# Will this change to a Trainium2 kernel pass its check?

The kernel runs 3 model parts in a row (w2v, aftf, olmo1) on the 8 cores of one Trainium2 chip. It is written with Tile and Bass and kept as a source tree under src/, which a build step joins into one file. The check builds it, runs it in the instruction-level simulator with the race detector on, and compares the outputs with a reference. The source before the change passes.

## The change

~~~diff
--- a/src/common/norm.py
+++ b/src/common/norm.py
@@ -15,7 +15,8 @@
         for i in range(self.pair):
             for h in range(2):
                 nc.vector.bn_stats(stats[:, i, h, :], x[:, i, h * (D // 2) : (h + 1) * (D // 2)])
-            nc.vector.bn_aggr(mv[:, i, :], stats[:, i].rearrange("p h s -> p (h s)"))
+            last = nc.vector.bn_aggr(mv[:, i, :], stats[:, i].rearrange("p h s -> p (h s)"))
+        self.last = last
         inverse_std(self.env, rstd[:], mv[:, :, 1], eps)
         return [(mv[:, i, 0:1], rstd[:, i : i + 1]) for i in range(self.pair)]
 class FeatureNorm:
--- a/src/schedule.py
+++ b/src/schedule.py
@@ -109,6 +109,7 @@
     env.links.scatter([(lands.mix1[:], mix[:])], "R p (S a) -> S p R a")
     rest.step(4)
     o = aftf_own.Own(env, a.over(), x, aftf.w_o, lands.mix1)
+    warm(env, 4, 1.2)
     env.stream.more(2, o.project())
     def finish_rest():
         rest.run()
@@ -120,6 +121,7 @@
     flat = "p k t -> p (k t)"
     env.links.gather([(lands.h2[:].rearrange("p r k t -> p r (k t)"), o.h[:].rearrange(flat))], "R p f -> S p R f")
     finish_rest()
+    warm(env, 4, 3.0)
     m = SharedMlp(env, o.space.over(), aftf, lands.h2, env.cols["aftf_b_mup"])
     env.stream.more(3, m.up(0))
     for i in range(1, aftf_config.HID_TILES):
@@ -127,10 +129,12 @@
     for i in range(KT):
         m.down(i)
     m.send(lands.share)
+    warm(env, 2, 4.5)
     y1 = env.hold.tile([P, KT, 64], BF16, "y1")
     env.stream.more(1, m.add_up(lands.share, o.z, y1))
     space = env.arena.space("work")
     entry.norm_gather(env, space, y1, lands.unit)
+    warm(env, 5, 5.5)
     h = entry.apply_gain(env, space, lands.unit)
     held = {}
     def send_y1():
@@ -140,9 +144,9 @@
         held["sent"] = output.send_rows(env, space, y, lands.y0)
     def load_residual():
         held["res"] = finish.residual(env, space, lands.y1)
-        env.nc.sync.dma_start(env.outs[1][:, :], lands.y1)
     hid = glu.hidden(env, space, olmo1.glu, h, {0: lambda _: send_y1(), 1: lambda _: send_y0(), 2: env.stream.resume, 4: lambda _: load_residual()})
     env.links.store(held["sent"], [(env.outs[0][:, :], lands.y0)])
+    env.nc.sync.dma_start(env.outs[1][:, :], lands.y1)
     return space, hid, held["res"]
 def last_part(env, weights, lands, state):
     space, hid, res = state
--- a/src/w2v/attend.py
+++ b/src/w2v/attend.py
@@ -7,10 +7,10 @@
 from src.w2v.mixing import Mixing
 from src.w2v.qkv import Heads, Projection
 PROJECT = [
-    *(("T", 0), ("T", 1), ("N", 1), ("N", 2), ("Q", 0, 0), ("K", 0, 0), ("V", 0, 0), ("T", 2), ("T", 3), ("N", 3), ("T", 4), ("N", 4)),
-    *(("Q", 0, 1), ("K", 0, 1), ("T", 5), ("V", 0, 1), ("T", 6), ("M", 2), ("Q", 1, 0), ("M", 2), ("K", 1, 0), ("T", 7), ("M", 2)),
-    *(("V", 1, 0), ("T", 8), ("M", 2), ("R", 0, 0), ("T", 9), ("M", 2), ("M", 2), ("Q", 1, 1), ("M", 2), ("M", 2), ("K", 1, 1), ("M", 2), ("M", 2)),
-    ("V", 1, 1),
+    *(("T", 0), ("T", 1), ("C", 1), ("C", 2), ("N", 1), ("W", 0.8), ("Q", 0, 0), ("K", 0, 0), ("V", 0, 0), ("W", 0.8), ("T", 2), ("T", 3)),
+    *(("C", 3), ("N", 2), ("W", 0.8), ("T", 4), ("C", 4), ("L",), ("N", 3), ("N", 4), ("Q", 0, 1), ("K", 0, 1), ("T", 5), ("V", 0, 1), ("T", 6)),
+    *(("M", 2), ("Q", 1, 0), ("M", 2), ("K", 1, 0), ("T", 7), ("M", 2), ("V", 1, 0), ("T", 8), ("M", 2), ("R", 0, 0), ("T", 9), ("M", 2)),
+    *(("M", 2), ("Q", 1, 1), ("M", 2), ("M", 2), ("K", 1, 1), ("M", 2), ("M", 2), ("V", 1, 1)),
 ]
 MIX_FIRST = [
     *(("E", 0, 0, 0), ("R", 0, 1), ("E", 0, 0, 1), ("M", 2), ("E", 0, 0, 2), ("M", 2), ("E", 0, 0, 3), ("M", 2), ("E", 0, 0, 4), ("M", 2)),
@@ -30,10 +30,10 @@
     entry.load(0, 2)
     env.stream.fill(1)
     entry.load(2, 5)
-    env.stream.fill(8)
     heads = Heads(env, work)
     proj = Projection(env, ring, weights.qkv, entry.h, heads)
     proj.load()
+    entry.statistics(0)
     entry.norm(0)
     proj.fold()
     more_loads()
@@ -45,7 +45,10 @@
             kind, *at = name
             steps[kind](*at)
     steps = {
+        "C": entry.statistics,
         "N": entry.norm,
+        "W": lambda us: warm(env, 7, us),
+        "L": lambda: env.stream.resume(entry.stats.last),
         "T": entry.turn,
         "Q": lambda s, c: proj.queries_or_keys(0, s, c),
         "K": lambda s, c: proj.queries_or_keys(1, s, c),
@@ -59,7 +62,6 @@
     for name in PROJECT:
         step(name)
     weights.qkv.done()
-    env.stream.fill(16)
     for name in MIX_FIRST:
         step(name)
     mixing.more_banks()
--- a/src/w2v/entry.py
+++ b/src/w2v/entry.py
@@ -7,15 +7,18 @@
         self.env = env
         self.x = [space.tile([P, 2, D], BF16, f"x_rows{i}") for i in range(TILES // 2)]
         self.h = space.tile([P, KT, TOKENS], BF16, "h_all")
-        self.stats = RowStats(env, space, 2, 3)
+        self.stats, self.columns = RowStats(env, space, 2, 3), {}
         self.turned = env.arena.banks((0, 1), [P, KT, P], BF16, "turned")
     def load(self, first, last):
         x = self.env.ins["w2v_x"][:, :].rearrange("(i t p) d -> i p t d", p=P, t=2)
         for i, tile in list(enumerate(self.x))[first:last]:
             fetch(self.env, self.env.tc.alloc_semaphore(f"x_rows{i}"), tile, [(tile[:], x[i])])
+    def statistics(self, pair):
+        self.columns[2 * pair], self.columns[2 * pair + 1] = self.stats(self.x[pair], EPS)
+        return self.stats.last
     def norm(self, pair):
-        for i, (mean, rstd) in enumerate(self.stats(self.x[pair], EPS)):
-            x = self.x[pair][:, i, :]
+        for t in (2 * pair, 2 * pair + 1):
+            x, (mean, rstd) = self.x[pair][:, t % 2, :], self.columns.pop(t)
             self.env.nc.vector.tensor_scalar(x, x, mean, rstd, ALU.subtract, ALU.mult)
     def turn(self, t):
         nc, x, ps = self.env.nc, self.x[t // 2][:, t % 2, :], self.turned()
~~~

## Review

The diff calls env.stream.resume with entry.stats.last, drops two env.stream.fill calls, and adds warm calls in src/schedule.py and src/w2v/attend.py. Where are resume, fill, more, warm and RowStats defined, and which lines of src/ use them?

~~~text
$ grep -rnE 'def (resume|fill|more|warm)\b|stream\.(resume|fill|more)|warm\(|import.*warm|RowStats|class Stream' src
src/schedule.py:20:from src.common.warm import warm
src/schedule.py:75:    warm(env, 4, 3.0)
src/schedule.py:102:    env.stream.more(3, f.last)
src/schedule.py:112:    env.stream.more(2, o.project())
src/schedule.py:124:    env.stream.more(3, m.up(0))
src/schedule.py:131:    env.stream.more(1, m.add_up(lands.share, o.z, y1))
src/schedule.py:144:    hid = glu.hidden(env, space, olmo1.glu, h, {0: lambda _: send_y1(), 1: lambda _: send_y0(), 2: env.stream.resume, 4: lambda _: load_residual()})
src/common/norm.py:6:class RowStats:
src/common/norm.py:44:            warm()
src/common/warm.py:2:def warm(env, bank, us):
src/common/stream.py:22:class Stream:
src/common/stream.py:31:    def fill(self, upto):
src/common/stream.py:49:    def more(self, count, gate):
src/common/stream.py:53:    def resume(self, gate):
src/w2v/own.py:7:from src.common.warm import warm
src/w2v/own.py:41:    fn.mean(lambda: warm(env, 4, 0.8))
src/w2v/own.py:43:    warm(env, 4, 1.3)
src/w2v/attend.py:3:from src.common.warm import warm
src/w2v/attend.py:29:    warm(env, 7, 4.5)
src/w2v/attend.py:31:    env.stream.fill(1)
src/w2v/attend.py:33:    env.stream.fill(8)
src/w2v/attend.py:62:    env.stream.fill(16)
src/w2v/entry.py:2:from src.common.norm import RowStats
src/w2v/entry.py:10:        self.stats = RowStats(env, space, 2, 3)
~~~

The grep placed Stream at src/common/stream.py:22 with fill at 31, more at 49 and resume at 53, and fill is called at src/w2v/attend.py:31, 33 and 62. What do fill, more and resume do with the gate, the pending loads and the ring slots, and does resume(entry.stats.last) replace fill(8) and fill(16)?

~~~text
$ cat -n src/common/stream.py | sed -n '1,75p'
1	from concourse import mybir
2	from src.common.arena import SLOTS
3	from src.common.base import BF16, P
4	WAIT = mybir.DependencyInfo(mybir.DependencyClass.Sync, mybir.DependencyReason.DATA)
5	SLOT = 4096
6	class Block:
7	    def __init__(self, stream, srcs):
8	        self.stream, self.srcs, self.views, self.over = stream, srcs, None, False
9	        assert all(s.shape[0] == P for s in srcs) and sum(s.shape[1] * s.shape[2] for s in srcs) <= SLOT
10	    @property
11	    def view(self):
12	        (one,) = self.views
13	        return one
14	    def done(self):
15	        self.stream.release(self)
16	def fetch(env, sem, tile, transfers, queue=None, behind=None):
17	    with env.tc.tile_critical(name="fetch", done={(sem, 16 * len(transfers)): [tile]}):
18	        if behind is not None:
19	            env.tc.add_manual_dep(env.tc.active_crit_inst, behind.ins.name, WAIT, reason="gate of the stream")
20	        for dst, src in transfers:
21	            (queue or env.nc.sync).dma_start(dst, src).then_inc(sem, 16)
22	class Stream:
23	    def __init__(self, env, slots):
24	        self.env, self.slots, self.blocks, self.loaded, self.freed = env, slots, [], 0, 0
25	        self.sems = [env.tc.alloc_semaphore(f"slot{i}") for i in range(SLOTS)]
26	        self.gate, self.paused = None, False
27	    def plan(self, loads):
28	        new = [Block(self, src if isinstance(src, list) else [src]) for src in loads]
29	        self.blocks += new
30	        return new
31	    def fill(self, upto):
32	        while self.loaded < min(upto, len(self.blocks)):
33	            block = self.blocks[self.loaded]
34	            slot, at, block.views = self.slots(), 0, []
35	            for src in block.srcs:
36	                _, k, n = src.shape
37	                block.views.append(slot[:, at : at + k * n].rearrange("p (k n) -> p k n", k=k))
38	                at += k * n
39	            fetch(self.env, self.sems[self.loaded % SLOTS], slot, list(zip(block.views, block.srcs)), behind=self.gate)
40	            self.loaded += 1
41	    def release(self, block):
42	        block.over = True
43	        while self.freed < len(self.blocks) and self.blocks[self.freed].over:
44	            self.freed += 1
45	        if not self.paused:
46	            self.fill(self.freed + SLOTS)
47	    def pause(self):
48	        self.paused = True
49	    def more(self, count, gate):
50	        self.gate = gate
51	        assert self.loaded + count <= self.freed + SLOTS
52	        self.fill(self.loaded + count)
53	    def resume(self, gate):
54	        self.paused, self.gate = False, gate
55	        self.fill(self.freed + SLOTS)
56	def row_tiles(w):
57	    return w[:, :].rearrange("(k p) n -> p k n", p=P)
58	def row_runs(w):
59	    return w[:, :].rearrange("(p k) n -> p k n", p=P)
~~~

stream.py:8-55 showed that resume sets a lasting gate and fills up to freed + SLOTS, and that block.views stays None until fill reaches a block. Where does src/w2v/attend.py use weights.qkv and proj.load, and in which order do the diff's steps stand relative to the fill at L?

~~~text
$ cat -n src/w2v/attend.py | sed -n '1,80p'
1	from src.common import tables
2	from src.common.base import BF16, CORES, P
3	from src.common.warm import warm
4	from src.w2v.config import OWN
5	from src.w2v.entry import Entry
6	from src.w2v.maxima import Maxima
7	from src.w2v.mixing import Mixing
8	from src.w2v.qkv import Heads, Projection
9	PROJECT = [
10	    *(("T", 0), ("T", 1), ("N", 1), ("N", 2), ("Q", 0, 0), ("K", 0, 0), ("V", 0, 0), ("T", 2), ("T", 3), ("N", 3), ("T", 4), ("N", 4)),
11	    *(("Q", 0, 1), ("K", 0, 1), ("T", 5), ("V", 0, 1), ("T", 6), ("M", 2), ("Q", 1, 0), ("M", 2), ("K", 1, 0), ("T", 7), ("M", 2)),
12	    *(("V", 1, 0), ("T", 8), ("M", 2), ("R", 0, 0), ("T", 9), ("M", 2), ("M", 2), ("Q", 1, 1), ("M", 2), ("M", 2), ("K", 1, 1), ("M", 2), ("M", 2)),
13	    ("V", 1, 1),
14	]
15	MIX_FIRST = [
16	    *(("E", 0, 0, 0), ("R", 0, 1), ("E", 0, 0, 1), ("M", 2), ("E", 0, 0, 2), ("M", 2), ("E", 0, 0, 3), ("M", 2), ("E", 0, 0, 4), ("M", 2)),
17	    *(("E", 0, 1, 0), ("M", 2), ("S", 0, 0), ("E", 0, 1, 1), ("M", 2), ("F", 0, 0), ("S", 0, 1), ("R", 1, 0)),
18	    *(("E", 0, 1, 2), ("M", 2), ("F", 0, 1), ("E", 0, 1, 3), ("M", 2), ("E", 0, 1, 4), ("M", 2), ("M", 2), ("S", 0, 2)),
19	]
20	MIX_SECOND = [
21	    *(("E", 1, 0, 0), ("F", 0, 2), ("S", 0, 3), ("E", 1, 0, 1), ("R", 1, 1), ("F", 0, 3), ("S", 0, 4), ("E", 1, 0, 2), ("F", 0, 4)),
22	    *(("E", 1, 0, 3), ("E", 1, 0, 4), ("E", 1, 1, 0), ("S", 1, 0), ("E", 1, 1, 1), ("F", 1, 0), ("S", 1, 1), ("E", 1, 1, 2), ("F", 1, 1)),
23	    *(("E", 1, 1, 3), ("E", 1, 1, 4), ("S", 1, 2), ("S", 1, 3), ("F", 1, 2), ("S", 1, 4), ("F", 1, 3), ("F", 1, 4)),
24	]
25	def attend(env, more_loads, weights, own):
26	    tables.switch(env, tables.LOGEXP)
27	    work, ring = env.arena.space("work"), env.arena.space("ring", skip=env.arena.base_of_slot(8))
28	    entry = Entry(env, ring)
29	    warm(env, 7, 4.5)
30	    entry.load(0, 2)
31	    env.stream.fill(1)
32	    entry.load(2, 5)
33	    env.stream.fill(8)
34	    heads = Heads(env, work)
35	    proj = Projection(env, ring, weights.qkv, entry.h, heads)
36	    proj.load()
37	    entry.norm(0)
38	    proj.fold()
39	    more_loads()
40	    mix = work.tile([P, CORES, OWN], BF16, "mix")
41	    maxima = Maxima(env, work, heads)
42	    mixing = Mixing(env, work, heads, proj.bias[:, 2:3], mix)
43	    def step(*names):
44	        for name in names:
45	            kind, *at = name
46	            steps[kind](*at)
47	    steps = {
48	        "N": entry.norm,
49	        "T": entry.turn,
50	        "Q": lambda s, c: proj.queries_or_keys(0, s, c),
51	        "K": lambda s, c: proj.queries_or_keys(1, s, c),
52	        "V": proj.values,
53	        "M": maxima.step,
54	        "R": maxima.rows,
55	        "E": mixing.exponentials,
56	        "S": mixing.sums,
57	        "F": mixing.turn,
58	    }
59	    for name in PROJECT:
60	        step(name)
61	    weights.qkv.done()
62	    env.stream.fill(16)
63	    for name in MIX_FIRST:
64	        step(name)
65	    mixing.more_banks()
66	    for name in MIX_SECOND:
67	        step(name)
68	    env.links.scatter([(own[:], mix[:])], "R p S a -> S p R a")
~~~

The stream lines read so far leave SLOTS, the banks and the arena unread, and the warm calls take bank numbers 4, 7, 2 and 5. Where does src/ set SLOTS, hand out banks, pause the stream, and use done?

~~~text
$ grep -rnE 'SLOTS|banks\(|\.bank\(|\.plan\(|\.pause\(|\.done\(\)|matmul_bank|psum' src
src/olmo1/finish.py:14:    ps = env.arena.bank(4 + t, [P, OUT], F32, "share_ps")
src/olmo1/glu.py:7:    banks = [arena.banks((2 * side, 2 * side + 1), [P, TOKENS], F32, f"glu_ps{side}") for side in range(2)]
src/olmo1/glu.py:19:            blocks[i - 1].done()
src/olmo1/glu.py:20:            blocks[i].done()
src/olmo1/glu.py:26:        ps = env.arena.bank(4 * (1 - t % 2) + c, [P, BANK], F32, "down_ps")
src/schedule.py:9:from src.common.arena import SLOTS, Arena
src/schedule.py:36:        env.stream = Stream(env, env.arena.space("ring").turns(SLOTS, [P, SLOT], BF16, "slot"))
src/schedule.py:81:        ups = arena.banks(banks, [P, cols.stop - cols.start], F32, "w2v_up_ps")
src/schedule.py:86:    env.stream.pause()
src/common/norm.py:30:        self.stat = lambda what: env.arena.bank(bank, [P, self.n], F32, f"{name}_{what}")
src/common/warm.py:5:    ps = env.arena.bank(bank, [P, BANK], F32, "warm_ps")
src/common/arena.py:5:SLOTS = 16
src/common/arena.py:6:ZONES = dict(hold=11 * KIB, lands=24 * KIB + 512, work=44 * KIB, ring=SLOTS * SLOT_BYTES)
src/common/arena.py:14:        self.psum = stack.enter_context(tc.psum_pool(name="banks", bufs=1))
src/common/arena.py:28:        return self.psum.tile(shape, dtype, name=name, offset=number * BANK_BYTES)
src/common/arena.py:29:    def banks(self, numbers, shape, dtype, name):
src/common/arena.py:30:        return Turns(lambda i: self.bank(numbers[i % len(numbers)], shape, dtype, name))
src/common/stream.py:2:from src.common.arena import SLOTS
src/common/stream.py:25:        self.sems = [env.tc.alloc_semaphore(f"slot{i}") for i in range(SLOTS)]
src/common/stream.py:39:            fetch(self.env, self.sems[self.loaded % SLOTS], slot, list(zip(block.views, block.srcs)), behind=self.gate)
src/common/stream.py:46:            self.fill(self.freed + SLOTS)
src/common/stream.py:51:        assert self.loaded + count <= self.freed + SLOTS
src/common/stream.py:55:        self.fill(self.freed + SLOTS)
src/common/mlp.py:46:            self.blocks[2 * j].done()
src/common/mlp.py:47:            self.blocks[2 * j + 1].done()
src/common/project.py:6:        self.held = [env.arena.bank(b, [P, self.per, n], F32, f"{name}{i}") for i, b in enumerate(numbers)]
src/common/rows.py:4:    ps = env.arena.bank(bank, [tokens, KT, P], BF16, f"{name}_ps")
src/common/rows.py:11:    ps = env.arena.bank(bank, [P, KT, tokens], BF16, f"{name}_ps")
src/common/columns.py:21:        ps = env.arena.bank(bank, [P, total], BF16, f"turn_{group}")
src/aftf/near.py:22:            ps = self.env.arena.bank(3 + r % 2, [P, TILES, P], BF16, "near_turn")
src/aftf/mlp.py:8:        self.ups = env.arena.banks((2, 3), [P, TOKENS], F32, "aftf_up_ps")
src/aftf/mlp.py:9:        self.downs = env.arena.banks((4, 2, 3), [P, TOKENS], F32, "aftf_down_ps")
src/aftf/mlp.py:16:            self.weights.up.done()
src/aftf/mlp.py:26:            self.weights.down.done()
src/aftf/mlp.py:31:        nc, ps = self.env.nc, self.env.arena.bank(4, [P, KT, OWN], F32, "aftf_sum_ps")
src/aftf/own.py:28:            block.done()
src/aftf/features.py:12:        ps = self.env.arena.bank(bank, [P, TOKENS], F32, f"aftf_proj{j}")
src/aftf/features.py:31:        self.weights.kvq.done()
src/aftf/features.py:33:        ps = self.env.arena.bank(bank, [P, TILES, P], BF16, f"{name}_turn")
src/aftf/features.py:42:        acc = self.env.arena.bank(bank, [P, TOKENS], F32, f"{name}_ps")
(56 lines in all)
~~~

attend.py:27-28 put Entry in the ring from base_of_slot(8), line 33 filled to 8 before PROJECT, and after it done() at line 61 fills to freed + SLOTS ahead of fill(16) at line 62. The grep showed SLOTS is 16, one pause at src/schedule.py:86, and Stream made at src/schedule.py:36. Where in schedule.py do pause and attend stand?

~~~text
$ cat -n src/schedule.py | sed -n '24,103p'
24	from src.w2v import config as w2v_config
25	from src.w2v import loads as w2v_loads
26	from src.w2v import output, own
27	from src.w2v.attend import attend
28	from src.w2v.config import FULL, NEXT, OWN, REST
29	def run(tc, ins, outs):
30	    with ExitStack() as st:
31	        env = Env(tc, tc.nc, ins, outs)
32	        env.arena = Arena(st, tc)
33	        env.hold = env.arena.space("hold")
34	        st.enter_context(tc.manual_schedule(engines={ENG.PE, ENG.SP, ENG.Activation, ENG.DVE}))
35	        env.consts, env.cols = Consts(env), Columns()
36	        env.stream = Stream(env, env.arena.space("ring").turns(SLOTS, [P, SLOT], BF16, "slot"))
37	        plan = env.stream.plan
38	        weights = (
39	            w2v_loads.Weights(plan(w2v_loads.loads(ins))),
40	            aftf_loads.Weights(plan(aftf_loads.loads(ins))),
41	            olmo1_loads.Weights(plan(olmo1_loads.loads(ins))),
42	        )
43	        lands = FirstLands(env)
44	        with session(env, lands, 3):
45	            state = first_part(env, weights, lands)
46	        lands = SecondLands(env)
47	        with session(env, lands, 5):
48	            state = second_part(env, weights, lands, state)
49	        lands = LastLands(env)
50	        with session(env, lands, 4):
51	            last_part(env, weights[2], lands, state)
52	def first_part(env, weights, lands):
53	    arena, (w2v, aftf, _) = env.arena, weights
54	    side = arena.space("lands", skip=12 * 1024)
55	    held = {}
56	    def more_loads():
57	        env.cols.load(env, env.hold, 6, "w2v", w2v_config.VECTORS, env.nc.gpsimd)
58	        env.cols.load(env, env.hold, 7, "rest", aftf_config.VECTORS + olmo1_config.VECTORS, env.nc.gpsimd)
59	        held["near"] = Near(env, side)
60	        held["rows"] = own.load_rows(env, side)
61	    attend(env, more_loads, w2v, lands.mix)
62	    env.cols.turn(env, "w2v")
63	    env.cols.turn(env, "rest")
64	    near = held["near"]
65	    near.exponentials()
66	    tail = arena.space("work")
67	    z = tail.tile([P, KT, OWN], F32, "w2v_z")
68	    h2 = tail.tile([P, KT, OWN], BF16, "w2v_h2")
69	    y = env.hold.tile([P, KT, OWN], BF16, "y0")
70	    every = slice(0, OWN)
71	    hids = {c.stop: tail.turns(4, [P, c.stop - c.start], BF16, f"w2v_hid{c.start}_{c.stop}") for c in (NEXT, REST)}
72	    scratch = tail.over()
73	    zb = scratch.tile([P, KT, OWN], BF16, "w2v_zb")
74	    res = own.residual(env, scratch, *held["rows"])
75	    warm(env, 4, 3.0)
76	    own.out_project(env, w2v.w_o, lands.mix, res, z, zb)
77	    wide_hids = scratch.turns(4, [P, OWN], BF16, "w2v_hid")
78	    own.norm(env, scratch, z, zb, h2)
79	    acc = Accumulators(env, (5, 6, 7), OWN, "w2v_acc")
80	    def mlp(js, cols, hid, banks, release):
81	        ups = arena.banks(banks, [P, cols.stop - cols.start], F32, "w2v_up_ps")
82	        return Pass(env, w2v.mlp, h2[:, :, cols], env.cols["w2v_b_up"], acc, ups, hid, js, cols, release)
83	    mlp(range(0, FULL), every, wide_hids, (0, 1, 2), True).run()
84	    own.add_bias(env, z)
85	    mlp(range(FULL, 8), NEXT, hids[NEXT.stop], (0, 1, 2), False).run()
86	    env.stream.pause()
87	    rest = mlp(range(FULL, 8), REST, hids[REST.stop], (0, 1), True)
88	    output.add_up(env, acc, z, y, NEXT)
89	    x, a = y[:, :, NEXT], tail.over()
90	    load = tables.switch(env, tables.LOGEXP)
91	    norm = aftf_own.first_norm(env, a, x)
92	    h = a.tile([P, KT, 64], BF16, "aftf_h")
93	    mix = a.tile([P, aftf_config.TOKENS], BF16, "aftf_mix")
94	    norm.mean()
95	    norm.variance(load, then=tables.GELU)
96	    aftf_own.gather_norm(env, norm, h, lands.h1)
97	    rest.step(4)
98	    near.turn()
99	    rest.step(6)
100	    f = Features(env, a.over(), aftf, lands.h1, near.turned)
101	    f.keys()
102	    env.stream.more(3, f.last)
103	    f.values()
~~~

The grep showed src/common/arena.py:5-6 with SLOTS 16 and the ring zone, and arena.py:14 and 28 with bank tiles at bank times BANK_BYTES in one psum pool. What does the arena do when a ring slot or a bank is claimed while an older tile at the same offset still has readers to come, and what does skip do?

~~~text
$ cat -n src/common/arena.py | sed -n '1,70p'
1	from math import prod
2	from concourse import mybir
3	from src.common.base import KIB
4	SLOT_BYTES = 8 * KIB
5	SLOTS = 16
6	ZONES = dict(hold=11 * KIB, lands=24 * KIB + 512, work=44 * KIB, ring=SLOTS * SLOT_BYTES)
7	LIMIT = 207 * KIB + 768
8	ALIGN = 32
9	BANK_BYTES = 2 * KIB
10	class Arena:
11	    def __init__(self, stack, tc):
12	        assert sum(ZONES.values()) <= LIMIT, sum(ZONES.values())
13	        self.sbuf = stack.enter_context(tc.sbuf_pool(name="arena", bufs=1))
14	        self.psum = stack.enter_context(tc.psum_pool(name="banks", bufs=1))
15	        self.base, at = {}, 0
16	        for name, size in ZONES.items():
17	            self.base[name] = at
18	            at += size
19	    @staticmethod
20	    def base_of_slot(n):
21	        return n * SLOT_BYTES
22	    def space(self, zone, skip=0, size=None):
23	        end = self.base[zone] + (ZONES[zone] if size is None else skip + size)
24	        assert end <= self.base[zone] + ZONES[zone]
25	        return Space(self, zone, self.base[zone] + skip, end)
26	    def bank(self, number, shape, dtype, name):
27	        assert number * BANK_BYTES + prod(shape[1:]) * mybir.dt.size(dtype) <= 8 * BANK_BYTES
28	        return self.psum.tile(shape, dtype, name=name, offset=number * BANK_BYTES)
29	    def banks(self, numbers, shape, dtype, name):
30	        return Turns(lambda i: self.bank(numbers[i % len(numbers)], shape, dtype, name))
31	class Turns:
32	    def __init__(self, make):
33	        self.make, self.count = make, 0
34	    def __call__(self):
35	        self.count += 1
36	        return self.make(self.count - 1)
37	class Space:
38	    def __init__(self, arena, zone, at, end):
39	        self.arena, self.zone, self.at, self.end = arena, zone, at, end
40	    def _take(self, shape, dtype):
41	        at, size = self.at, prod(shape[1:]) * mybir.dt.size(dtype)
42	        self.at += -(-size // ALIGN) * ALIGN
43	        assert self.at <= self.end, f"{self.zone}: {self.at - self.end} bytes too many"
44	        return at
45	    def tile(self, shape, dtype, name):
46	        return self.arena.sbuf.tile(shape, dtype, name=name, offset=self._take(shape, dtype))
47	    def turns(self, n, shape, dtype, name):
48	        places = [self._take(shape, dtype) for _ in range(n)]
49	        return Turns(lambda i: self.arena.sbuf.tile(shape, dtype, name=name, offset=places[i % n]))
50	    def over(self):
51	        return Space(self.arena, self.zone, self.at, self.end)
~~~

schedule.py:86 is the sole pause and follows attend at line 61, and arena.py:21-49 places tiles at fixed offsets, so slot 8 starts where attend.py:27 starts Entry. Those lines did not show the allocation rule on overlap. What sizes and uses do Projection and its qkv block have, and who reads entry.h after L?

~~~text
$ cat -n src/w2v/qkv.py | sed -n '1,80p'
1	from src.common.base import ACT, ALU, BANK, BF16, F32, KT, P
2	from src.common.stream import fetch
3	from src.w2v.config import CHUNKS, E, HEADS, SEG_TILES, TILES, TOKENS
4	class Heads:
5	    def __init__(self, env, space):
6	        nc = env.nc
7	        self.q = space.tile([P, HEADS, TOKENS], BF16, "q_heads")
8	        self.k = space.tile([P, HEADS, TOKENS], BF16, "k_heads")
9	        self.v = space.tile([P, TILES, HEADS, E + 1], BF16, "v_heads")
10	        for h in range(HEADS):
11	            other = self.other(h)
12	            nc.vector.memset(self.q[other, h, :], 0.0)
13	            nc.vector.memset(self.k[other, h, :], 0.0)
14	            nc.gpsimd.memset(self.k[other.start : other.start + 1, h, :], 1.0)
15	        nc.vector.memset(self.v[:, :, :, E : E + 1], 1.0)
16	    @staticmethod
17	    def own(h):
18	        return slice(E * h, E * h + E)
19	    @staticmethod
20	    def other(h):
21	        return slice(E * (1 - h), E * (1 - h) + E)
22	class Projection:
23	    def __init__(self, env, space, block, h, heads):
24	        self.env, self.h, self.heads, self.block = env, h, heads, block
25	        self.w = [space.tile([P, KT, P], BF16, f"qkv_gained{j}") for j in range(3)]
26	        self.bias = env.hold.tile([P, 3], F32, "qkv_bias")
27	        self.ps = env.arena.banks((2, 3), [P, BANK], F32, "qk_ps")
28	        self.vps = env.arena.banks((4,), [P, BANK // P, P], F32, "v_ps")
29	    def load(self):
30	        env = self.env
31	        self.gain, self.shift = (env.hold.tile([P, KT], BF16, f"norm_{n}") for n in "gb")
32	        self.rows = env.hold.tile([3, P], BF16, "qkv_bias_rows")
33	        order = "(p k) -> p k"
34	        for tile, name in ((self.gain, "w2v_g_a"), (self.shift, "w2v_b_a")):
35	            fetch(env, env.tc.alloc_semaphore(name), tile, [(tile[:], env.ins[name][:].rearrange(order, p=P))], env.nc.scalar)
36	        biases = [(self.rows[j : j + 1, :], env.ins[f"w2v_b_{n}"][:].unsqueeze(0)) for j, n in enumerate("qkv")]
37	        fetch(env, env.tc.alloc_semaphore("w2v_b_qkv"), self.rows, biases, env.nc.scalar)
38	    def fold(self):
39	        env, nc, g, shift = self.env, self.env.nc, self.gain[:], self.shift
40	        own = env.hold.tile([P, 3], F32, "qkv_own_bias")
41	        turned = env.arena.bank(5, [P, 4], BF16, "bias_turn")
42	        nc.tensor.transpose(turned[:, 0:3], self.rows[:], env.consts.identity[0:3, 0:3])
43	        nc.vector.tensor_copy(own[:], turned[:, 0:3])
44	        ps = env.arena.bank(5, [P, 3], F32, "bias_ps")
45	        for j, w in enumerate(self.block.views):
46	            for k in range(KT):
47	                nc.tensor.matmul(ps[:, j : j + 1], w[:, k, :], shift[:, k : k + 1], start=k == 0, stop=k == KT - 1)
48	        for j, w in enumerate(self.block.views):
49	            eng = nc.gpsimd if j else nc.vector
50	            eng.tensor_tensor(self.w[j][:], w, g.unsqueeze(2).broadcast_to([P, KT, P]), ALU.mult)
51	        nc.vector.tensor_tensor(self.bias[:], ps[:], own[:], ALU.add)
52	    def queries_or_keys(self, j, s, c):
53	        nc, heads, ps = self.env.nc, self.heads, self.ps()
54	        first, last = (s * SEG_TILES + t for t in CHUNKS[c])
55	        at, n, dst = first * P, (last - first) * P, (heads.q, heads.k)[j]
56	        for k in range(KT):
57	            nc.tensor.matmul(ps[:, :n], self.w[j][:, k, :], self.h[:, k, at : at + n], start=k == 0, stop=k == KT - 1)
58	        for hd in range(HEADS):
59	            own = heads.own(hd)
60	            nc.scalar.activation(dst[own, hd, at : at + n], ps[own, :n], ACT.Identity, bias=self.bias[own, j : j + 1])
61	    def values(self, s, c):
62	        nc, heads, ps = self.env.nc, self.heads, self.vps()
63	        first, last = (s * SEG_TILES + t for t in CHUNKS[c])
64	        for t in range(first, last):
65	            for k in range(KT):
66	                nc.tensor.matmul(ps[:, t - first, :], self.h[:, k, t * P : (t + 1) * P], self.w[2][:, k, :], start=k == 0, stop=k == KT - 1)
67	        src = ps[:, : last - first, :].rearrange("p t (h e) -> p t h e", h=HEADS)
68	        nc.scalar.copy(heads.v[:, first:last, :, 0:E], src)
~~~

Entry's five x_rows tiles, h_all and the stats tiles are claimed from the ring at slot 8, and the fill at L would claim slots in the same part of the ring. Those lines did not show what Tile does on such a claim. Where does lib/concourse treat a tile claimed over a live tile, release of the older one, or a later use?

~~~text
$ grep -rnE 'overlap|released|already freed|use.after|stale|deadlock|Deadlock|cycle' lib/concourse/tile.py
(library or docs, not printed)
~~~

qkv.py:57 and 66 read entry.h and w tiles of the ring after L, and the grep in lib/concourse/tile.py did not show the claim rule. What do the docs say happens when a tile is claimed at an offset under a live tile that is used again later?

~~~text
$ grep -rnE 'offset=|same offset|overlap|older tile|last use|releases? (of )?(the|a) (tile|slot)|still (used|read|live)|deadlock' docs
(library or docs, not printed)
~~~

The grep pointed to docs/trainium-docs/programming-models/02-tile.md:48, on tiles placed with offset= and the wait of their first write; the rest of that line was cut. What do lines 40 to 72 say of an old tile that is read or written after a newer tile covers its bytes?

~~~text
$ cat -n docs/trainium-docs/programming-models/02-tile.md | sed -n '40,72p'
(library or docs, not printed)
~~~

Line 48 says that among tiles placed with offset= the first write to one is held back until those already written on the same bytes have been used for the last time. Which lines of src/ issue work on nc.sync, does maxima or another PROJECT step need it behind L, and how many turns do RowStats tiles have?

~~~text
$ grep -rnE 'nc\.sync|dma_start|fetch\(|def store|mv = |rstd = |rstd, |self\.(mv|rstd|pair)|, stats|stats = |def inverse_std|class Maxima|def rows' src
src/olmo1/finish.py:5:    eng = env.nc.sync
src/olmo1/finish.py:8:    eng.dma_start(res[:], y1_rows[0:TOKENS, bass.ds(col, OUT)].rearrange("(t p) c -> p t c", p=P))
src/olmo1/finish.py:20:def store(env, land, t):
src/olmo1/finish.py:22:    env.nc.sync.dma_start(dst, land.y2[t][:])
src/schedule.py:143:        env.nc.sync.dma_start(env.outs[1][:, :], lands.y1)
src/common/norm.py:3:def inverse_std(env, out, var, eps):
src/common/norm.py:9:        self.env, self.pair = env, pair
src/common/norm.py:10:        self.stats = space.turns(turns, [P, pair, 2, stats], F32, "row_stats")
src/common/norm.py:11:        self.mv = space.turns(turns, [P, pair, aggr], F32, "row_mv")
src/common/norm.py:12:        self.rstd = space.turns(turns, [P, pair], F32, "row_rstd")
src/common/norm.py:14:        nc, stats, mv, rstd = self.env.nc, self.stats(), self.mv(), self.rstd()
src/common/norm.py:15:        for i in range(self.pair):
src/common/norm.py:18:            nc.vector.bn_aggr(mv[:, i, :], stats[:, i].rearrange("p h s -> p (h s)"))
src/common/norm.py:20:        return [(mv[:, i, 0:1], rstd[:, i : i + 1]) for i in range(self.pair)]
src/common/norm.py:29:        self.rstd = space.tile([P, self.n], F32, f"{name}_rstd")
src/common/norm.py:50:        first, last = inverse_std(self.env, self.rstd[:], var[:], self.eps)
src/common/norm.py:57:            nc.vector.tensor_tensor(out[:, half, :], self.cg[:, half, :], self._spread(self.rstd[:]), ALU.mult)
src/common/stream.py:16:def fetch(env, sem, tile, transfers, queue=None, behind=None):
src/common/stream.py:21:            (queue or env.nc.sync).dma_start(dst, src).then_inc(sem, 16)
src/common/stream.py:39:            fetch(self.env, self.sems[self.loaded % SLOTS], slot, list(zip(block.views, block.srcs)), behind=self.gate)
src/common/columns.py:17:        fetch(env, env.tc.alloc_semaphore(f"cols_{group}"), stage, transfers, queue)
src/common/exchange.py:22:                    env.nc.gpsimd.dma_start(dst(0), src)
src/common/exchange.py:26:    def store(self, sent, stores):
src/common/exchange.py:32:                    env.nc.gpsimd.dma_start(out, land)
src/aftf/near.py:12:        fetch(env, env.tc.alloc_semaphore("pos"), self.pos, [(self.pos[:], src)], env.nc.gpsimd)
src/w2v/maxima.py:3:class Maxima:
src/w2v/maxima.py:19:    def rows(self, s, c):
src/w2v/own.py:13:    queue.dma_start(rows[:], x[bass.ds(pid * n, n), :])
src/w2v/own.py:15:    queue.dma_start(tail[:], x[bass.ds(pid * TAIL + HEAD_ROWS, TAIL), :])
src/w2v/qkv.py:35:            fetch(env, env.tc.alloc_semaphore(name), tile, [(tile[:], env.ins[name][:].rearrange(order, p=P))], env.nc.scalar)
src/w2v/qkv.py:37:        fetch(env, env.tc.alloc_semaphore("w2v_b_qkv"), self.rows, biases, env.nc.scalar)
src/w2v/entry.py:10:        self.stats = RowStats(env, space, 2, 3)
src/w2v/entry.py:15:            fetch(self.env, self.env.tc.alloc_semaphore(f"x_rows{i}"), tile, [(tile[:], x[i])])
src/w2v/entry.py:19:            self.env.nc.vector.tensor_scalar(x, x, mean, rstd, ALU.subtract, ALU.mult)
~~~

Those SP lines show maxima without any DMA, norm.py:10-12 with three kinds of tile in turns, entry.py:10 with a last argument of 3, and exchange.py:32 storing on gpsimd. The warm banks 4 and 2 of the schedule.py hunks are not yet decided. Which banks do the Own, SharedMlp and Features code of src/aftf claim, and in which methods do their matmuls and reads stand?

~~~text
$ grep -rnE 'bank|matmul\(|transpose\(|^    def |ps\b.*(activation|tensor_copy|copy)|held|(activation|copy|tensor_tensor)\(.*(ps|acc|held)' src/aftf
src/aftf/near.py:5:    def __init__(self, env, space):
src/aftf/near.py:13:    def exponentials(self):
src/aftf/near.py:20:    def turn(self):
src/aftf/near.py:22:            ps = self.env.arena.bank(3 + r % 2, [P, TILES, P], BF16, "near_turn")
src/aftf/near.py:24:                self.env.nc.tensor.transpose(ps[:, t, :], self.rows[:, t, r * P : (r + 1) * P], self.env.consts.identity[:])
src/aftf/near.py:25:            self.env.nc.vector.tensor_copy(self.turned[:, r, r * P :], ps[:, r:, :].rearrange("p t c -> p (t c)"))
src/aftf/mlp.py:4:    def __init__(self, env, space, weights, h, b_up):
src/aftf/mlp.py:8:        self.ups = env.arena.banks((2, 3), [P, TOKENS], F32, "aftf_up_ps")
src/aftf/mlp.py:9:        self.downs = env.arena.banks((4, 2, 3), [P, TOKENS], F32, "aftf_down_ps")
src/aftf/mlp.py:10:    def up(self, i):
src/aftf/mlp.py:13:            last = nc.tensor.matmul(ps[:], self.weights.up.view[:, k, i * P : (i + 1) * P], self.h[:, :, k, :], start=k == 0, stop=k == KT - 1)
src/aftf/mlp.py:14:        nc.scalar.activation(self.hid[:, i, :], ps[:], ACT.Gelu_apprx_tanh, bias=self.b_up[:, i : i + 1])
src/aftf/mlp.py:18:    def down(self, m):
src/aftf/mlp.py:22:            nc.tensor.matmul(ps[:], w, self.hid[:, i, :], start=i == 0, stop=i == HID_TILES - 1)
src/aftf/mlp.py:24:        copy(self.part[:, :, m, :], ps[:].rearrange("p (s t) -> p s t", t=OWN))
src/aftf/mlp.py:27:    def send(self, land):
src/aftf/mlp.py:30:    def add_up(self, land, z, y):
src/aftf/mlp.py:31:        nc, ps = self.env.nc, self.env.arena.bank(4, [P, KT, OWN], F32, "aftf_sum_ps")
src/aftf/mlp.py:33:            last = nc.tensor.matmul(ps[:].rearrange("p m t -> p (m t)"), self.env.consts.identity[:], land[:, r, :], start=r == 0, stop=r == CORES - 1)
src/aftf/mlp.py:34:        nc.vector.tensor_tensor(y[:], ps[:], z[:], ALU.add)
src/aftf/own.py:13:    def __init__(self, env, space, x, w_o, mix):
src/aftf/own.py:21:    def project(self):
src/aftf/own.py:25:        acc.drain(lambda ps, m: nc.vector.tensor_tensor(self.z[:, m, :], ps, self.res[:, m, :], ALU.add))
src/aftf/own.py:30:    def second_norm(self):
src/aftf/features.py:4:    def __init__(self, env, space, weights, h, near_t):
src/aftf/features.py:7:        self.heavy, self.held = space.tile(flat, BF16, "heavy"), space.tile(flat, BF16, "heavy_v")
src/aftf/features.py:11:    def _project(self, j, bank):
src/aftf/features.py:12:        ps = self.env.arena.bank(bank, [P, TOKENS], F32, f"aftf_proj{j}")
src/aftf/features.py:14:            self.last = self.env.nc.tensor.matmul(ps[:], self.weights.kvq.views[j][:, k, :], self.h[:, :, k, :], start=k == 0, stop=k == KT - 1)
src/aftf/features.py:16:    def keys(self):
src/aftf/features.py:22:        nc.scalar.activation(self.heavy[:], ps[:], ACT.Exp, bias=shift[:])
src/aftf/features.py:23:    def values(self):
src/aftf/features.py:25:        self.env.nc.vector.scalar_tensor_tensor(self.held[:], ps[:], self.env.cols["aftf_b_v"][:, 0:1], self.heavy[:], ALU.add, ALU.mult)
src/aftf/features.py:26:    def gates(self):
src/aftf/features.py:29:        nc.scalar.activation(self.gate[:], ps[:], ACT.Tanh, bias=half[:], scale=0.5)
src/aftf/features.py:32:    def _turn(self, x, name, bank):
src/aftf/features.py:33:        ps = self.env.arena.bank(bank, [P, TILES, P], BF16, f"{name}_turn")
src/aftf/features.py:35:            self.env.nc.tensor.transpose(ps[:, t, :], x[:, t * P : (t + 1) * P], self.env.consts.identity[:])
src/aftf/features.py:37:    def turns(self):
src/aftf/features.py:38:        den, num = self._turn(self.heavy, "den", 4), self._turn(self.held, "num", 3)
(45 lines in all)
~~~

The grep showed banks of near, mlp and features, but no bank number of own: down evacuates its bank by copy at mlp.py:24, add_up claims bank 4 itself at line 31, and Own drains inside project. It showed bank 4 in Features.turns (features.py:38) but not every holder of it between schedule.py:103 and 112, so that stays open, as does the later outs[1] store. Does the changed kernel pass the check?

## Verdict

1. L replaces fill(8) and fill(16). Before it no block is released, so freed is 0 and resume (stream.py:53-55) fills to 0 + 16. Slots 8 to 15 lie on Entry's ring space (attend.py:27-28).
2. Formerly qkv.done() and fill(16) came after V(1,1). Now the guard is Tile's rule for tiles placed with offset= (02-tile.md:48): the first write to one waits for the last use of those already written on its bytes. x, h_all, the gained weights and all statistics (C 4 precedes L) are written first before L, so the rule covers them.
3. This risk weighs most: the SP queue may stand until V(1,1). The grep for DMA lines shows none in maxima.py, and Entry's loads precede L, so likely no cycle.
4. Statistics: norm.py:10-12 uses the turns value 3 from entry.py:10. C 3 reuses the turn of C 0 after N 0, C 4 that of C 1 after N 1: closed.
5. Slot counts: done() leads to freed 1 and 17 loads, as before; each of the first 16 slots has its own semaphore.
6. Warm bank 2: mlp.py:24 copies each bank out in down, and add_up uses bank 4 (line 31): closed. Banks 4, 5 and 7 elsewhere: likely safe, not all users read, open.
7. The outs[1] store, issued on SP, moves later in the program, still after the residual read (finish.py:5-8); the landing's lifetime was not read, open and weighed low.

Forecast: passes.

## The check

~~~text
tile_stack_w2v_aftf_olmo1.py: 37 modules, 1224 lines
Relative error of output 0 in the simulator: 3.455e-03
Relative error of output 1 in the simulator: 4.605e-03
Relative error of output 2 in the simulator: 5.628e-03
1 passed
~~~

## What the pass rests on

The check passed, with three relative errors below 0.006, so nothing left open above made it fail, though a pass does not show why. The changed PROJECT line puts C 4 ahead of L, and stream.py:55 fills at L over Entry's ring bytes. Does safety rest on that order?

C 4 before L makes the last RowStats tiles (norm.py:10-12) written before the fill at L claims a slot over their ring bytes; Tile's rule then makes that slot's load wait for them. With L first, C 4 claims statistics tiles on the bytes of a slot already claimed. Their first write would wait for that slot's last use, a weight block read after PROJECT, while its load waits for the last use of Entry's tiles, which needs N 4 and so C 4. The build should find the cycle and refuse the kernel.

~~~diff
--- a/src/w2v/attend.py
+++ b/src/w2v/attend.py
@@ -8,7 +8,7 @@
 from src.w2v.qkv import Heads, Projection
 PROJECT = [
     *(("T", 0), ("T", 1), ("C", 1), ("C", 2), ("N", 1), ("W", 0.8), ("Q", 0, 0), ("K", 0, 0), ("V", 0, 0), ("W", 0.8), ("T", 2), ("T", 3)),
-    *(("C", 3), ("N", 2), ("W", 0.8), ("T", 4), ("C", 4), ("L",), ("N", 3), ("N", 4), ("Q", 0, 1), ("K", 0, 1), ("T", 5), ("V", 0, 1), ("T", 6)),
+    *(("C", 3), ("N", 2), ("W", 0.8), ("T", 4), ("L",), ("C", 4), ("N", 3), ("N", 4), ("Q", 0, 1), ("K", 0, 1), ("T", 5), ("V", 0, 1), ("T", 6)),
     *(("M", 2), ("Q", 1, 0), ("M", 2), ("K", 1, 0), ("T", 7), ("M", 2), ("V", 1, 0), ("T", 8), ("M", 2), ("R", 0, 0), ("T", 9), ("M", 2)),
     *(("M", 2), ("Q", 1, 1), ("M", 2), ("M", 2), ("K", 1, 1), ("M", 2), ("M", 2), ("V", 1, 1)),
 ]
~~~

Likely a deadlock at the build: Tile's scheduler should stop with a message on tile slots or releases, with row_stats or its bn_stats write on the vector engine waiting for a ring slot, before any core runs.

~~~text
tile_stack_w2v_aftf_olmo1.py: 37 modules, 1224 lines
E   concourse.bass_interp.DeadlockException: Deadlock detected!
E   Tile slot_478 (needed by I-4347, InstRemoteWaitInc from src/common/stream.py:17) is waiting for a slot of tag 'offset=155136 bytes=8192 bufs=1 align_bytes=32' of pool 'arena' (bufs=1); live tiles on the bytes of that tag's free slots: x_rows3_123.
E   If tiles on the same bytes must be live at the same time, give one of them other bytes, for example with offset= or a larger ring window.
Core 0 deadlocked waiting for tile slot slot_478 (space=SB, bytes=1048576, tag=Some("offset=155136 bytes=8192 bufs=1 align_bytes=32_arena_95")) in I-4347
(cores stuck: [0]; every core's waits and its program are in check.log)
1 failed
~~~

## Why

In the changed PROJECT list of src/w2v/attend.py, C 4 precedes L, so the last statistics stand before `resume` (stream.py:53-55) fills ring slots over Entry's bytes. By 02-tile.md:48, the first write to a tile placed with offset= waits for the last use of tiles written earlier on its bytes. That order passed; with L ahead of C 4 the build deadlocked: slot_478, loaded through stream.py:17, waited while x_rows3 was live. N 3 and T 7, which still use x_rows3, follow C 4 in both lists. The swap also gives L the gate of C 3, and the printed message does not show C 4 waiting, so that half of the circle stays inferred. In both versions that passed, Entry's statistics came before the fill over its ring bytes; with that fill ahead of C 4, the build deadlocked.

Read before the verdict: src/common/stream.py:1-75, src/w2v/attend.py:1-80, src/schedule.py:24-103, src/common/arena.py:1-70, src/w2v/qkv.py:1-80, docs/trainium-docs/programming-models/02-tile.md:40-72.
